# Will this change to a Trainium2 kernel pass its check?

The kernel runs 3 model parts in a row (f5, fnetb, gmlpl) on the 8 cores of one Trainium2 chip. It is written with Tile and Bass and kept as a source tree under src/, which a build step joins into one file. The check builds it, runs it in the instruction-level simulator with the race detector on, and compares the outputs with a reference. The source before the change passes.

## The change

~~~diff
--- a/src/common/consts.py
+++ b/src/common/consts.py
@@ -12,9 +12,8 @@
     stack = np.tile(np.eye(16, dtype=np.float32), (8, 1))
     return np.concatenate([eye, stack, swap, lower], axis=1)
 def order():
-    p = np.arange(128)
-    token = 32 * (p // 16) + p % 16
-    return np.stack([token, token + 16], axis=1).astype(np.float32), np.arange(256, dtype=np.float32)
+    token = 2 * np.arange(128)
+    return np.stack([token, token + 1], axis=1).astype(np.float32), np.arange(256, dtype=np.float32)
 class Consts:
     def __init__(self, arena, region):
         at = region.take
--- a/src/common/exchange.py
+++ b/src/common/exchange.py
@@ -14,8 +14,10 @@
     broadcast(cc, every[:, :, :], mine[:, :], slot, repeat="R p f -> S p R f")
 def scatter_columns(cc, every, mine, slot=0):
     broadcast(cc, every[:, :, :], mine[:, :], slot, rearrange="R p (S a) -> S p R a")
-def gather_halves(cc, every, mine, slot=0, block=False):
-    broadcast(cc, every[:, :, :], mine, slot, block, repeat="R (u q) f -> S (R q) u f", sizes={"q": 16})
+def gather_halves(cc, every, mine, slot=0):
+    broadcast(cc, every[:, :, :], mine, slot, repeat="R (u q) f -> S (R q) u f", sizes={"q": 16})
+def gather_pairs(cc, every, mine, slot=0):
+    broadcast(cc, every[:, :, :], mine, slot, repeat="R (q u) f -> S (R q) u f", sizes={"q": 16})
 def scatter_rows(cc, recv, part, slot=0):
     broadcast(cc, recv, part, slot, rearrange="R (S q) f -> S (R q) f")
 def engines(mask, n):
--- a/src/f5/config.py
+++ b/src/f5/config.py
@@ -5,6 +5,6 @@
 EPS = 1e-6
 SCALE = 0.125
 PER_CORE = D // CORES
-WARM_FIRST, WARM_TURN, WARM_MIX, WARM_NORM, WARM_TOKENS = 16, 24, 18, 9, 8
+WARM_FIRST, WARM_TURN, WARM_MIX, WARM_NORM, WARM_TOKENS = 16, 24, 18, 9, 12
 WARM_STEP = 5
 
--- a/src/f5/stages.py
+++ b/src/f5/stages.py
@@ -48,8 +48,6 @@
         with sections.open("vectors0", "pe act dve") as s:
             tables.turn(nc, arena, s, f, consts, 6)
             vectors.spread(nc, arena, s, f, consts)
-        with sections.open("rest", "pe dve") as s:
-            tail.rest(nc, arena, s, b, consts)
         keep_warm(nc, arena, sections, consts, 4, WARM_TOKENS)
         share_tokens(tc, cc, f.x0, [y[0:64, :] for y in b.y], 2)
         to_sibling(tc, cc, [[(f.xp[64:, 384 * h : 384 * h + 384], b.y[h][0:64, :]) for h in range(2)]])
--- a/src/fnetb/config.py
+++ b/src/fnetb/config.py
@@ -4,5 +4,5 @@
 KH = KD // 2
 EPS = 1e-6
 HALF_D = D // 2
-WARM_MIX, WARM_NORM, WARM_END, WARM_STEP, WARM_SHARE, WARM_SPREAD = 14, 3, 8, 4, 4, 5
+WARM_MIX, WARM_NORM, WARM_END, WARM_STEP, WARM_SHARE, WARM_SPREAD = (4, 14), 3, 8, 4, 4, 5
 
--- a/src/fnetb/stages.py
+++ b/src/fnetb/stages.py
@@ -1,11 +1,12 @@
 from src.common.exchange import open_to, share_tokens, stored_by_first, to_first, to_sibling
 from src.common.warm import Pulse, keep_warm
+from src.f5 import tail
 from src.fnetb import layer as fnet
 from src.fnetb import norm2, vectors
 from src.fnetb.config import WARM_END, WARM_MIX, WARM_SHARE, WARM_SPREAD, WARM_STEP
 from src.gmlpl import tables as gm_tables
 from src.gmlpl.loads import gmlp_loads
-from src.outputs import y0_moves, y0_shared
+from src.outputs import y0_moves, y0_sent, y0_shared
 def crossed(recv, part):
     return [(recv[0:64, :], part[64:, :]), (recv[64:, :], part[0:64, :])]
 def run(k, me):
@@ -16,21 +17,24 @@
     stream.together(vectors.load(f, ins, 1))
     stream.hold()
     stream.load(weights[1][:1])
-    stream.hold(2)
-    stream.load(weights[1][1:])
     for i in range(2):
-        y0 = (b.y0[:, :, :], b.y0_half[:, :, :], b.y0_rest[:, :, :]) if i == 0 else ()
-        with open_to(tc, *(r[:, :] for r in f.mixr), *y0, sems=5 if i == 0 else 3, tied=False) as cc:
+        with open_to(tc, *(r[:, :] for r in f.mixr), sems=3, tied=False, stream="pair") as cc:
             with sections.open(f"mixed{i}", "pe act dve") as s:
                 fnet.mixed(nc, arena, s, f, consts, i, stream)
-            keep_warm(nc, arena, sections, consts, 4, WARM_MIX)
+            if i == 0:
+                with sections.open("rest", "pe dve") as s:
+                    tail.rest(nc, arena, s, b, consts)
+                stream.hold()
+                stream.load(weights[1][1:])
+            keep_warm(nc, arena, sections, consts, 4, WARM_MIX[i])
             to_sibling(tc, cc, [crossed(f.mixr[h], f.mixp[h]) for h in range(2)])
-            if i == 0:
-                to_first(tc, cc, y0_moves(b), 3)
+        if i == 0:
+            with open_to(tc, b.y0[:, :, :], b.y0_half[:, :, :], b.y0_rest[:, :, :], sems=2, tied=False, stream="first") as cc:
+                to_first(tc, cc, y0_moves(b))
         with sections.open(f"fed{i}", "pe act dve pool") as s:
             fnet.fed(nc, arena, s, f, cols, consts, i, stream)
         keep_warm(nc, arena, sections, consts, 2, WARM_END)
-        with open_to(tc, *(r[:, :] for r in f.recv), sems=3, tied=False) as cc:
+        with open_to(tc, *(r[:, :] for r in f.recv), sems=3, tied=False, stream="pair") as cc:
             to_sibling(tc, cc, [crossed(f.recv[h], f.part[h]) for h in range(2)])
         if i == 1:
             with sections.open("masked", "dve pool") as s:
@@ -48,7 +52,9 @@
             with sections.open("vectors1", "pe act dve") as s:
                 vectors.spread(nc, arena, s, f, consts)
             keep_warm(nc, arena, sections, consts, 6, WARM_SPREAD)
+            stream.hold()
+            stored_by_first(tc, y0_shared(outs[0], f.x0))
             stream.hold(2)
             gmlp_loads(stream, g, own, ins, me)
-            stored_by_first(tc, y0_shared(outs[0], f.x0))
+            stored_by_first(tc, y0_sent(outs[0], b))
 
--- a/src/gmlpl/gate.py
+++ b/src/gmlpl/gate.py
@@ -5,7 +5,7 @@
 def constant_side(nc, arena, s, g, consts):
     for j in range(KF):
         out = arena.bank(1 + j, T)
-        nc.tensor.matmul(out, consts.ones[:, :], g.bpos[:, :], start=True, stop=False)
+        nc.tensor.matmul(out, consts.ones[:, :], g.bpos[:, :].rearrange("p (n u) -> p u n", u=2), start=True, stop=False)
         for u in range(KT):
             nc.tensor.matmul(out, g.bs[:, j * 128 : (j + 1) * 128], g.wpT[:, u, :], start=False, stop=False)
 def normed(nc, s, g, consts):
--- a/src/gmlpl/loads.py
+++ b/src/gmlpl/loads.py
@@ -5,13 +5,12 @@
     w = ins["gmlpl_w_in0"]
     for row in (g.bv, g.bpos, g.bout):
         stream.tc.nc.gpsimd.memset(row[:, :], 0.0)
-    wp = ins["gmlpl_w_pos0"].rearrange("(c u q) t -> u c q t", c=8, u=2)
-    bp = ins["gmlpl_b_pos0"].rearrange("(c u q) o -> o u c q", c=8, u=2)
+    wp = ins["gmlpl_w_pos0"].rearrange("(n u) t -> u n t", u=2)
     stream.together([(g.wp_rows[:, u, :], wp[u]) for u in range(2)])
     stream.load([(g.w_v[:, :, :], chunks(w[:, bass.ds(me * MINE + 3072, MINE)])), (g.w_u[:, :, :], chunks(w[:, bass.ds(me * MINE, MINE)]))])
     stream.load([(g.bv[0:1, :], ins["gmlpl_b_in0"][bass.ds(me * MINE + 3072, MINE)].unsqueeze(0))])
     stream.load([own.load("b_u", ins["gmlpl_b_in0"][bass.ds(me * MINE, MINE)])])
     stream.load([(dst[:, :], ins["gmlpl_" + n].partition_broadcast(128)) for n, dst in (("g_s0", g.gs), ("b_s0", g.bs))])
-    stream.together([(g.bpos[0:1, u * 128 : (u + 1) * 128], bp[:, u]) for u in range(2)])
+    stream.load([(g.bpos[0:1, :], ins["gmlpl_b_pos0"].rearrange("n o -> o n"))])
     stream.load([(g.w_out[:, :, :], chunks(ins["gmlpl_w_out0"])), (g.bout[0:1, :], ins["gmlpl_b_out0"].unsqueeze(0))])
 
--- a/src/gmlpl/stages.py
+++ b/src/gmlpl/stages.py
@@ -1,4 +1,4 @@
-from src.common.exchange import gather_columns, gather_halves, open_to, scatter_rows, stored_by_first, to_first
+from src.common.exchange import gather_columns, gather_pairs, open_to, scatter_rows, stored_by_first, to_first
 from src.common.warm import Pulse, keep_warm
 from src.fnetb import norm2
 from src.fnetb.config import WARM_STEP
@@ -6,16 +6,16 @@
 from src.gmlpl import norm as gm_norm
 from src.gmlpl import project as gm_project
 from src.gmlpl.config import WARM_PARTS
-from src.outputs import blocks_of, y0_sent
+from src.outputs import blocks_of
 def run(k):
     nc, tc, arena, sections, stream, consts, outs = k.nc, k.tc, k.arena, k.sections, k.stream, k.consts, k.outs
-    b, f, g, cols, own = k.b, k.f, k.g, k.cols, k.own
+    f, g, cols, own = k.f, k.g, k.cols, k.own
     with open_to(tc, g.xall[:, :, :]) as cc:
         with sections.open("own", "pe dve pool") as s:
             pulse = Pulse(nc, arena, s, consts, 0, WARM_STEP)
             ready = norm2.second_norm(nc, s, f, consts, 1, [g.xcat[:, 384 * h : 384 * h + 384] for h in range(2)], stream, pulse)
             gm_norm.own_rows(nc, s, g, consts, ready, pulse)
-        gather_halves(cc, g.xall, g.xn[:, :])
+        gather_pairs(cc, g.xall, g.xn[:, :])
     with open_to(tc, g.vall[:, :, :]) as cc:
         with sections.open("project", "pe act dve") as s:
             gm_project.run(nc, arena, s, g, cols, own, consts)
@@ -25,17 +25,18 @@
     with open_to(tc, g.recv0[:, :], g.recv1[:, :], sems=2) as cc:
         with sections.open("gate", "pe act dve pool") as s:
             gate.run(nc, arena, s, g, consts)
+        with sections.open("constants", "pe") as s:
             total.constant_side(nc, arena, s, g, consts)
         keep_warm(nc, arena, sections, consts, 4, WARM_PARTS)
         for u in range(2):
             scatter_rows(cc, g.recv[u][:, :], g.part[u][:, :], u)
+    stream.hold()
+    stored_by_first(tc, blocks_of(outs[1], g.y1, 2))
     with open_to(tc, g.y2[0][:, :], g.y2[1][:, :], sems=4) as cc:
         with sections.open("total", "pe act dve") as s:
-            total.run(nc, arena, s, g, consts)
-        stored_by_first(tc, y0_sent(outs[0], b))
-        stored_by_first(tc, blocks_of(outs[1], g.y1, 2))
+            total.run(nc, arena, s, g, consts, stream)
         for u in range(2):
             to_first(tc, cc, [(lambda r: g.y2[u][16 * r : 16 * r + 16, :], g.y[u][:, :])], 2 * u)
-    dst = outs[2].rearrange("(c u q) d -> u c q d", c=8, u=2)
+    dst = outs[2].rearrange("(n u) d -> u n d", u=2)
     stored_by_first(tc, [(dst[u], g.y2[u][:, :]) for u in range(2)], two=True)
 
--- a/src/gmlpl/tables.py
+++ b/src/gmlpl/tables.py
@@ -7,8 +7,7 @@
         ready = s.up("dve", nc.vector.scalar_tensor_tensor(rows, consts.index[:, :], consts.order[:, u : u + 1], rows, ALU.is_le, ALU.mult))
         s.wait(nc.gpsimd, ready)
         for v in range(KT):
-            src = rows.rearrange("t (c u q) -> t u c q", u=2, q=16)[:, v, :, :]
-            last = nc.gpsimd.tensor_copy(g.wp_turn[:, u, v * 128 : (v + 1) * 128].rearrange("t (c q) -> t c q", c=8), src)
+            last = nc.gpsimd.tensor_copy(g.wp_turn[:, u, v * 128 : (v + 1) * 128], rows.rearrange("t (n u) -> t u n", u=2)[:, v, :])
         s.up("pool", last)
     s.keep(g.wp_rows[:, :, :], g.wp_turn[:, :, :], consts.index[:, :], consts.order[:, :], by="dve pool")
 def token_weights(nc, arena, s, g, own, consts, bank):
--- a/src/gmlpl/total.py
+++ b/src/gmlpl/total.py
@@ -4,12 +4,14 @@
 def constant_side(nc, arena, s, g, consts):
     for u, _, out, at in places(arena):
         nc.tensor.matmul(out, consts.ones[:, 0:16], g.bout[:, at], start=True, stop=False)
-        last = nc.tensor.matmul(out, consts.eye[0:ROWS, 16 * u : 16 * u + 16], g.xcat[0:ROWS, at], start=False, stop=False)
+        last = nc.tensor.matmul(out, consts.eye[0:ROWS, u:ROWS:2], g.xcat[0:ROWS, at], start=False, stop=False)
     s.up("pe", last)
-    s.keep(g.bout[:, :], g.xcat[:, :], by="pe")
-def run(nc, arena, s, g, consts):
+    s.keep(g.bout[:, :], g.xcat[:, :], consts.all[:, :], consts.ones[:, :], *arena.banks(*range(4)), by="pe")
+def run(nc, arena, s, g, consts, stream):
     for u, h, out, at in places(arena):
         mark = s.up("pe", nc.tensor.matmul(out, consts.stack, g.recv[u][:, at], start=False, stop=True))
+        if u + h == 0:
+            stream.step(nc.tensor)
         engine, line = ((nc.scalar, "act"), (nc.vector, "dve"))[h]
         s.wait(engine, mark)
         move = engine.copy if h == 0 else engine.tensor_copy
~~~

## Review

This listing asks which files src/ holds, so that the stream and arena code behind the change can be located.

~~~text
$ wc -l src/*
    1 src/NAME
  206 src/build.py
   33 src/common/arena.py
   26 src/common/columns.py
   49 src/common/consts.py
   66 src/common/exchange.py
   25 src/common/norm.py
   26 src/common/pieces.py
   43 src/common/section.py
   28 src/common/stream.py
   21 src/common/warm.py
  112 src/f5/attention.py
    9 src/f5/config.py
   32 src/f5/ffn.py
   48 src/f5/front.py
   48 src/f5/ln1.py
   27 src/f5/loads.py
   44 src/f5/modulate.py
   32 src/f5/norm2.py
   31 src/f5/oproj.py
   39 src/f5/plan.py
   98 src/f5/project.py
   34 src/f5/rope.py
   56 src/f5/stages.py
   16 src/f5/tail.py
    7 src/fnetb/config.py
   29 src/fnetb/ffn.py
   22 src/fnetb/layer.py
   11 src/fnetb/loads.py
   28 src/fnetb/mix.py
   27 src/fnetb/norm1.py
   30 src/fnetb/norm2.py
   15 src/fnetb/partial.py
   27 src/fnetb/plan.py
   53 src/fnetb/stages.py
   15 src/fnetb/tables.py
   20 src/fnetb/vectors.py
    7 src/gmlpl/config.py
   51 src/gmlpl/gate.py
   16 src/gmlpl/loads.py
   19 src/gmlpl/norm.py
   17 src/gmlpl/plan.py
   50 src/gmlpl/project.py
   40 src/gmlpl/stages.py
   23 src/gmlpl/tables.py
   17 src/gmlpl/total.py
   16 src/main.py
   12 src/outputs.py
   40 src/schedule.py
 1742 total
~~~

The listing named src/common/stream.py with 28 lines. What do stream.hold, stream.load, stream.together and stream.step do, and which engine and counts do they use?

~~~text
$ cat -n src/common/stream.py | sed -n '1,28p'
1	RING = 8
2	class Stream:
3	    def __init__(self, tc):
4	        self.tc, self.n = tc, 0
5	        self.ring = [tc.alloc_semaphore(f"load_{i}") for i in range(RING)]
6	        self.pace, self.steps = tc.alloc_semaphore("pace"), 0
7	    def load(self, loads, queue=None):
8	        queue = queue or self.tc.nc.sync
9	        for dst, src in loads:
10	            sem = self.ring[self.n % RING]
11	            with self.tc.tile_critical(name=f"load_{self.n}", done={(sem, 16): [dst.tensor.ap()]}):
12	                queue.dma_start(out=dst, in_=src).then_inc(sem, 16)
13	            self.n += 1
14	    def together(self, loads, queue=None):
15	        sem = self.ring[self.n % RING]
16	        whole = {dst.tensor.name: dst.tensor.ap() for dst, _ in loads}
17	        with self.tc.tile_critical(name=f"load_{self.n}", done={(sem, 16 * len(loads)): list(whole.values())}):
18	            for dst, src in loads:
19	                (queue or self.tc.nc.sync).dma_start(out=dst, in_=src).then_inc(sem, 16)
20	        self.n += 1
21	    def step(self, engine):
22	        engine.nop().then_inc(self.pace, 1)
23	        self.steps += 1
24	    def hold(self, ahead=1):
25	        with self.tc.tile_critical(name=f"hold_{self.steps + ahead}", done={}):
26	            self.tc.nc.sync.wait_ge(self.pace, self.steps + ahead)
27	def chunks(w):
28	    return w.rearrange("(k p) n -> p k n", p=128)
~~~

Streams: hold waits on sync for pace at steps plus ahead (src/common/stream.py lines 24 to 26), step adds one on its engine. Open hazards: hold targets that no later step reaches, bank clashes of rest in mixed0, token order. Where do step and hold stand?

~~~text
$ grep -rnE '\.step\(|\.hold\(|stream\.steps|\.order\b|stream=|open_to\(|keep_warm\(|WARM_MIX|gather_halves' src
src/gmlpl/stages.py:1:from src.common.exchange import gather_columns, gather_halves, open_to, scatter_rows, stored_by_first, to_first
src/gmlpl/stages.py:13:    with open_to(tc, g.xall[:, :, :]) as cc:
src/gmlpl/stages.py:18:        gather_halves(cc, g.xall, g.xn[:, :])
src/gmlpl/stages.py:19:    with open_to(tc, g.vall[:, :, :]) as cc:
src/gmlpl/stages.py:23:    with open_to(tc, g.y1[:, :, :], sems=2, tied=False, stream="first") as cc:
src/gmlpl/stages.py:25:    with open_to(tc, g.recv0[:, :], g.recv1[:, :], sems=2) as cc:
src/gmlpl/stages.py:29:        keep_warm(nc, arena, sections, consts, 4, WARM_PARTS)
src/gmlpl/stages.py:32:    with open_to(tc, g.y2[0][:, :], g.y2[1][:, :], sems=4) as cc:
src/gmlpl/tables.py:7:        ready = s.up("dve", nc.vector.scalar_tensor_tensor(rows, consts.index[:, :], consts.order[:, u : u + 1], rows, ALU.is_le, ALU.mult))
src/gmlpl/tables.py:13:    s.keep(g.wp_rows[:, :, :], g.wp_turn[:, :, :], consts.index[:, :], consts.order[:, :], by="dve pool")
src/schedule.py:35:    k = SimpleNamespace(nc=nc, tc=tc, ins=ins, outs=outs, arena=arena, sections=sections, stream=stream, consts=consts, early=early, cols=cols,
src/common/warm.py:6:def keep_warm(nc, arena, sections, consts, bank, n, **where):
src/common/consts.py:25:        self.order = arena.place("order", at([128, 2], F32), [128, 2], F32)
src/common/consts.py:40:        return [(self.order[:, :], token[:, :]), (self.index[:, :], index[:].partition_broadcast(128))]
src/common/exchange.py:7:def open_to(tc, *outs, sems=1, tied=True, stream=None):
src/common/exchange.py:8:    with tc.collective(replica_groups=GROUP, shared_outs=list(outs), sems=sems, alternate_barrier_sems=not tied, stream=stream) as cc:
src/common/exchange.py:17:def gather_halves(cc, every, mine, slot=0, block=False):
src/fnetb/stages.py:5:from src.fnetb.config import WARM_END, WARM_MIX, WARM_SHARE, WARM_SPREAD, WARM_STEP
src/fnetb/stages.py:17:    stream.hold()
src/fnetb/stages.py:19:    stream.hold(2)
src/fnetb/stages.py:23:        with open_to(tc, *(r[:, :] for r in f.mixr), *y0, sems=5 if i == 0 else 3, tied=False) as cc:
src/fnetb/stages.py:26:            keep_warm(nc, arena, sections, consts, 4, WARM_MIX)
src/fnetb/stages.py:32:        keep_warm(nc, arena, sections, consts, 2, WARM_END)
src/fnetb/stages.py:33:        with open_to(tc, *(r[:, :] for r in f.recv), sems=3, tied=False) as cc:
src/fnetb/stages.py:41:            with open_to(tc, f.x1[:, :, :], sems=2) as cc:
src/fnetb/stages.py:50:            keep_warm(nc, arena, sections, consts, 6, WARM_SPREAD)
src/fnetb/stages.py:51:            stream.hold(2)
src/fnetb/mix.py:11:            stream.step(nc.tensor)
src/fnetb/config.py:7:WARM_MIX, WARM_NORM, WARM_END, WARM_STEP, WARM_SHARE, WARM_SPREAD = 14, 3, 8, 4, 4, 5
src/fnetb/layer.py:15:    stream.step(nc.vector)
src/fnetb/norm2.py:11:            stream.step(nc.vector)
src/f5/stages.py:1:from src.common.exchange import gather_halves, open_to, scatter_columns, share_tokens, to_sibling
src/f5/stages.py:4:from src.f5.config import D, WARM_MIX, WARM_TOKENS
src/f5/stages.py:12:    with open_to(tc, b.near[:, :, :]) as cc:
src/f5/stages.py:15:        gather_halves(cc, b.near, b.near_rows[:, :])
src/f5/stages.py:20:    with open_to(tc, b.mixR[:, :, :], b.far[:, :, :], sems=2) as cc:
src/f5/stages.py:22:        stream.hold()
src/f5/stages.py:26:        gather_halves(cc, b.far, b.far_rows[:, :], 1)
src/f5/stages.py:34:        stream.hold()
src/f5/stages.py:42:    keep_warm(nc, arena, sections, consts, 4, WARM_MIX)
(45 lines in all)
~~~

The grep showed steps at src/fnetb/mix.py line 11 (PE), layer.py line 15 (DVE) and norm2.py line 11 (DVE), with five of 45 lines cut. At which condition does mix.py step, and what banks does it use?

~~~text
$ cat -n src/fnetb/mix.py | sed -n '1,28p'
1	from src.fnetb import partial
2	from src.fnetb.config import HALF_D, KH, MINE, SLOTS
3	def over_tokens(nc, arena, s, f, x, stream):
4	    marks = []
5	    for k in range(KH):
6	        out = arena.bank(k, 2 * MINE)
7	        for j in range(SLOTS):
8	            last = nc.tensor.matmul(out, x[:, j, k * 128 : (k + 1) * 128], f.ct[:, j, :, :], start=j == 0, stop=j == SLOTS - 1)
9	        done = s.up("pe", last)
10	        if k == 0:
11	            stream.step(nc.tensor)
12	        if k % 2:
13	            s.wait(nc.vector, done)
14	            marks.append(s.up("dve", nc.vector.tensor_copy(f.uT[:, k, :], out)))
15	        else:
16	            s.wait(nc.scalar, done)
17	            marks.append(s.up("act", nc.scalar.copy(f.uT[:, k, :], out)))
18	    return marks
19	def over_features(nc, arena, s, f, x_own, marks):
20	    for h in range(2):
21	        at = slice(h * HALF_D, (h + 1) * HALF_D)
22	        out = arena.bank(6 + h, HALF_D)
23	        for k in range(KH):
24	            if h == 0:
25	                s.wait(nc.tensor, marks[k])
26	            for part, table in enumerate((f.cosd, f.sind)):
27	                last = nc.tensor.matmul(out, f.uT[:, k, part * MINE : (part + 1) * MINE], table[:, k, at], start=k + part == 0, stop=k == KH - 1 and part == 1)
28	        partial.leave(nc, s, f, h, out, s.up("pe", last), f.mixp, x_own)
~~~

The same grep put a DVE step at line 15 of src/fnetb/layer.py. In which function does it stand?

~~~text
$ cat -n src/fnetb/layer.py | sed -n '1,22p'
1	from src.common.norm import Norm
2	from src.common.warm import Pulse, warm
3	from src.fnetb import ffn, mix, norm1, partial
4	from src.fnetb.config import EPS, WARM_NORM, WARM_STEP
5	def mixed(nc, arena, s, f, consts, i, stream):
6	    x, x_own = f.x[i], (f.xp, f.x2)[i]
7	    mix.over_features(nc, arena, s, f, x_own, mix.over_tokens(nc, arena, s, f, x, stream))
8	    s.keep(x_own[:, :], f.z[:, :], by="dve")
9	    s.keep(x[:, :, :], f.ct[:, :, :, :], f.uT[:, :, :], f.cosd[:, :, :], f.sind[:, :, :], *arena.banks(0, 2, 6), by="pe act dve")
10	def fed(nc, arena, s, f, cols, consts, i, stream):
11	    norm = Norm(nc, s, EPS, f.stats[:, :, :], f.mv[:, :], f.rstd[:, :], consts.minus_half[:, :])
12	    pulse = Pulse(nc, arena, s, consts, 2, WARM_STEP)
13	    for h in range(2):
14	        partial.arrive(nc, s, f, h, f.mixr, norm, pulse)
15	    stream.step(nc.vector)
16	    warm(nc, arena, consts, 2, WARM_NORM)
17	    marks, res = norm1.first_norm(nc, arena, s, f, cols, consts, i, norm)
18	    hidden = ffn.up(nc, arena, s, f, cols, i, marks)
19	    ffn.down(nc, arena, s, f, i, hidden, res)
20	    s.keep(f.xT[:, :, :], *f.up[i].all(), *f.down[i].all(), f.hT[:, :, :], cols.cols[:, :], consts.all[:, :], *arena.banks(*range(8)), by="pe act dve")
21	    s.keep(f.z[:, :], f.zn[:, :], f.res[:, :], f.stats[:, :, :], f.mv[:, :], f.rstd[:, :], f.nbias[:, :], f.ga[:, :], f.bab[:, :],
22	           f.mixr[0][:, :], f.mixr[1][:, :], consts.minus_half[:, :], by="act dve pool")
~~~

The same grep put a DVE step at line 11 of src/fnetb/norm2.py. How many steps does second_norm make per call, and on what condition?

~~~text
$ cat -n src/fnetb/norm2.py | sed -n '1,30p'
1	from concourse import mybir
2	from src.common.norm import Norm
3	from src.fnetb import partial
4	from src.fnetb.config import EPS, HALF_D
5	ALU = mybir.AluOpType
6	def second_norm(nc, s, f, consts, i, out16, stream, pulse):
7	    norm = Norm(nc, s, EPS, f.stats2[:, :, :], f.mv2[:, :], f.rstd2[:, :], consts.minus_half[:, :])
8	    for h in range(2):
9	        partial.arrive(nc, s, f, h, f.recv, norm, pulse)
10	        if h == 1:
11	            stream.step(nc.vector)
12	    norm.finish()
13	    centred = []
14	    for h in range(2):
15	        at = slice(h * HALF_D, (h + 1) * HALF_D)
16	        centred.append(s.up("dve", nc.vector.scalar_tensor_tensor(f.z[:, at], f.z[:, at], f.mv2[:, 0:1], f.gb[:, at], ALU.subtract, ALU.mult)))
17	    pulse(centred[0])
18	    s.wait(nc.vector, norm.ready)
19	    for h in range(2):
20	        at = slice(h * HALF_D, (h + 1) * HALF_D)
21	        s.wait(nc.vector, centred[h])
22	        last = s.up("dve", nc.vector.scalar_tensor_tensor(out16[h], f.z[:, at], f.rstd2[:, :], f.bb[:, at], ALU.mult, ALU.add), *((out16[h],) if i == 0 else ()))
23	        if h == 0:
24	            pulse(last)
25	    s.keep(f.recv[0][:, :], f.recv[1][:, :], f.stats2[:, :, :], f.mv2[:, :], f.rstd2[:, :], consts.minus_half[:, :], f.z[:, :], f.gb[:, :], f.bb[:, :], by="dve pool")
26	    return last
27	def residual(nc, s, f):
28	    s.wait(nc.gpsimd, s.up("pool", nc.gpsimd.tensor_scalar(f.x2[:, :], f.z[:, :], f.rstd2[:, :], None, ALU.mult)))
29	    s.up("pool", nc.gpsimd.tensor_tensor(f.x2[:, :], f.x2[:, :], f.bb[:, :], ALU.add), f.x2[:, :])
30	    s.keep(f.z[:, :], f.rstd2[:, :], f.bb[:, :], by="pool")
~~~

The change moves tail.rest out of src/f5/stages.py to a section behind mixed0 in fnetb. What does rest in src/f5/tail.py run?

~~~text
$ cat -n src/f5/tail.py | sed -n '1,16p'
1	from src.common.norm import Norm
2	from src.common.warm import Pulse
3	from src.f5 import ffn, norm2, oproj
4	from src.f5.config import EPS, OWN, WARM_STEP
5	def run(nc, arena, s, b, consts, cols, stream):
6	    norm = Norm(nc, s, EPS, b.stats[0:OWN, 0, :, :], b.mv[0:OWN, 0, :], b.rstd[0:OWN, 0, :], consts.minus_half[0:OWN, :])
7	    pulse = Pulse(nc, arena, s, consts, 4, WARM_STEP)
8	    ready = oproj.project_out(nc, arena, s, b, consts, norm, stream, pulse)
9	    marks = norm2.second_norm(nc, arena, s, b, consts, norm, ready, pulse)
10	    hidden = ffn.up(nc, arena, s, b, cols, marks)
11	    s.at(hidden[-1], *arena.banks(2, 4, 6))
12	    ffn.down(nc, arena, s, b, consts, ffn.READ_BY_FNET, {0: ready[0], 384: ready[1]}, hidden)
13	    s.keep(b.mixR[:, :, :], *b.w_up.all(), b.xn1[:, :], b.h2T[:, :, :], b.x_own[:, :], b.mod[:, :], cols.cols[:, :], consts.all[:, :], by="pe act dve")
14	    s.keep(b.stats[:, :, :, :], b.mv[:, :, :], b.rstd[:, :, :], b.nbias[:, :, :], consts.minus_half[:, :], by="pe act dve pool")
15	def rest(nc, arena, s, b, consts):
16	    ffn.down(nc, arena, s, b, consts, ffn.REST, {})
~~~

Line 35 of src/schedule.py builds the namespace k that the stages take. Moved rest holds b tensors live longer, so memory placement decides. In what order are the buffers placed and the stages run?

~~~text
$ cat -n src/schedule.py | sed -n '1,40p'
1	from types import SimpleNamespace
2	from concourse import mybir
3	from src.common.arena import F32, Arena, Region
4	from src.common.columns import Columns
5	from src.common.consts import Consts
6	from src.common.section import Sections
7	from src.common.stream import Stream
8	from src.f5 import stages as f5
9	from src.f5.plan import Buffers
10	from src.fnetb import loads
11	from src.fnetb import stages as fnetb
12	from src.fnetb.plan import Buffers as FnetBuffers
13	from src.gmlpl import stages as gmlpl
14	from src.gmlpl.plan import Buffers as GmlpBuffers
15	ORDERED = (mybir.EngineType.PE, mybir.EngineType.Activation, mybir.EngineType.DVE, mybir.EngineType.Pool, mybir.EngineType.SP)
16	K = 1024
17	ZONES = dict(ffn=(0, 64 * K), fnet=(64 * K, 54 * K), proj=(118 * K, 16 * K), front=(134 * K, 49 * K), f5=(183 * K, 15 * K + 512), small=(198 * K + 512, 512), const=(199 * K, 5 * K), ct=(204 * K, 2 * K), act=(158 * K, 25 * K))
18	def run(tc, ins, outs):
19	    nc = tc.nc
20	    ins = {k: v[(slice(None),) * len(v.shape)] for k, v in ins.items()}
21	    outs = [v[:, :] for v in outs]
22	    arena = Arena(nc, 206 * K)
23	    const = Region(*ZONES["const"])
24	    consts = Consts(arena, const)
25	    early = Columns(arena, const, "early", [("b_mod", 48), ("b_q", 1), ("b_k", 1), ("b_v", 1)])
26	    parts = [(f"{v}_a{i}", 6) for i in (0, 1) for v in "gb"]
27	    cols = Columns(arena, const, "vectors", parts + [("g_g", 8), ("g_b", 8), ("b_up", 16), ("b_up0", 12), ("b_up1", 12)])
28	    own = Columns(arena, const, "own", [("b_u", 3)])
29	    b = Buffers(arena, ZONES)
30	    f = FnetBuffers(arena, ZONES)
31	    g = GmlpBuffers(arena, ZONES, 36 * K)
32	    sections, stream = Sections(tc), Stream(tc)
33	    scratch = nc.dram_tensor("gate_rows", [48, 128], F32)
34	    weights = [loads.weights(f, ins, i) for i in range(2)]
35	    k = SimpleNamespace(nc=nc, tc=tc, ins=ins, outs=outs, arena=arena, sections=sections, stream=stream, consts=consts, early=early, cols=cols,
36	                        own=own, b=b, f=f, g=g, weights=weights, scratch=scratch)
37	    with tc.manual_schedule(engines=set(ORDERED)):
38	        me = f5.run(k)
39	        fnetb.run(k, me)
40	        gmlpl.run(k)
~~~

Rest uses b tensors whose offsets are set in the f5 plan. At which offsets does src/f5/plan.py place y0, y0_half, y0_rest, mixR and the weights that rest reads?

~~~text
$ cat -n src/f5/plan.py | sed -n '1,39p'
1	from src.common.arena import BF16, F32, Region
2	from src.common.pieces import Cols, Rows
3	from src.f5.config import D, E, FF, KD, KF, KT, OWN, T
4	class Buffers:
5	    def __init__(self, arena, zones):
6	        def lay(region, **tensors):
7	            for name, (shape, dtype) in tensors.items():
8	                setattr(self, name, arena.place("f5_" + name, region.take(shape, dtype), shape, dtype))
9	        def rest(region):
10	            return Region(region.next, region.end - region.next)
11	        region = Region(*zones["ffn"])
12	        self.w_up = Cols(arena, region, "f5_w_up", [128, KD, FF], 4)
13	        self.w_down = Rows(arena, region, "f5_w_down", [128, KF, D], 4)
14	        self.w_o = Rows(arena, Region(*zones["proj"]), "f5_w_o", [128, KD, D], 2)
15	        front = Region(*zones["front"])
16	        lay(front, wq=([128, KD, 128], BF16), wk=([128, KD, 128], BF16), wv=([128, KD, 128], BF16), hT=([128, KD, T], BF16))
17	        region = rest(front)
18	        self.x = Rows(arena, region, "f5_x", [128, KT, D], KT)
19	        lay(region, w_near=([128, 2 * D], BF16), w_far=([128, 4 * D], BF16))
20	        lay(rest(front), qcos=([128, T], BF16), kcos=([128, T], BF16), qsin=([128, T], BF16), ksin=([128, T], BF16),
21	            q0=([128, T], BF16), q1=([128, T], BF16), k0=([128, T], BF16), k1=([128, T], BF16),
22	            v=([128, KT, 2, E + 1], BF16), pT=([128, 2, KT, T // 2], BF16),
23	            mix=([128, KT, 128], BF16), mixT=([128, T], BF16), mixR=([128, KD, OWN], BF16))
24	        lay(rest(front), hidT=([128, KF, OWN], BF16), y_a=([OWN, 384], BF16), y_b=([OWN, 384], BF16), y_rest=([OWN, 256], BF16))
25	        self.y = (self.y_a, self.y_b)
26	        lay(Region(*zones["front"]), rows=([128, 2 * D], BF16), x1=([OWN, D], F32), xn1=([OWN, D], BF16), h2T=([128, KD, OWN], BF16))
27	        lay(Region(*zones["f5"]), y0=([32, 8, 768], BF16))
28	        lay(Region(zones["fnet"][0] + 46 * 1024, 8 * 1024), y0_half=([64, 8, 384], BF16))
29	        lay(Region(*zones["front"]), y0_rest=([OWN, 8, 256], BF16))
30	        lay(Region(zones["front"][0] + 42 * 1024, 2048), junk=([128, D], BF16))
31	        lay(Region(zones["front"][0] + 47 * 1024, 2048), near=([128, 1, 128], F32), far=([128, 2, 128], F32),
32	            stats6=([128, KT, 2, 6], F32), mv6=([128, KT, 2], F32), rstd6=([128, KT, 1], F32), nbias6=([128, KT, 1], F32))
33	        lay(Region(zones["fnet"][0] + 4096, 3072), cos2=([128, KT, 128], BF16), sin2=([128, KT, 128], BF16))
34	        lay(Region(zones["f5"][0] + 6 * 1024, 1024), near_rows=([16, 128], F32), far_rows=([32, 128], F32))
35	        lay(Region(*zones["f5"]), cs=([128, 2, KT, 32], BF16), cosT=([128, T], BF16), sinT=([128, T], BF16), near_part=([128, 16], F32), far_part=([128, 32], F32), cond=([1, 128], BF16), half=([128, 1], F32),
36	            x_own=([OWN, D], BF16), gates=([OWN, 2, D], F32),
37	            nbias=([128, 3, 1], F32), mod=([128, 48], F32), modT=([48, 128], F32),
38	            silu=([128, 1], F32), silu16=([128, 1], BF16), stats=([128, 3, 2, 6], F32), mv=([128, 3, 2], F32),
39	            rstd=([128, 3, 1], F32), negmax16=([128, 2 * KT], BF16), rsum=([128, 3, 1], F32))
~~~

The f tensors may share bytes with b tensors now read later. At which offsets does src/fnetb/plan.py place mixp, mixr, part, recv and the others?

~~~text
$ cat -n src/fnetb/plan.py | sed -n '1,27p'
1	from src.common.arena import BF16, F32, Region
2	from src.common.pieces import Cols, Rows
3	from src.fnetb.config import D, HALF_D, HALF_FF, KD, KF, KH, MINE, SLOTS
4	class Buffers:
5	    def __init__(self, arena, zones):
6	        def lay(region, **tensors):
7	            for name, (shape, dtype) in tensors.items():
8	                setattr(self, name, arena.place("fn_" + name, region.take(shape, dtype), shape, dtype))
9	        first, second = Region(*zones["fnet"]), Region(*zones["ffn"])
10	        lay(first, cosd=([128, KH, D], BF16), sind=([128, KH, D], BF16))
11	        self.up = [Cols(arena, region, f"fn_up{i}", [128, KD, HALF_FF], 2) for i, region in enumerate((first, second))]
12	        self.down = [Rows(arena, region, f"fn_down{i}", [128, KF, D], 2) for i, region in enumerate((first, second))]
13	        lay(Region(zones["f5"][0], 4096), ct_rows=([128, 2, SLOTS * 128], BF16), ct_turn=([128, 2, SLOTS, 128], BF16))
14	        lay(Region(*zones["proj"]), rows=([128, 5 * D], BF16), ga=([128, D], BF16), gb=([128, D], BF16), bb=([128, D], BF16))
15	        lay(Region(*zones["act"]), x0=([128, SLOTS, HALF_D], BF16), mixp0=([128, HALF_D], BF16), mixp1=([128, HALF_D], BF16),
16	            mixr0=([128, HALF_D], BF16), mixr1=([128, HALF_D], BF16), uT=([128, KH, 2 * MINE], BF16), z=([128, D], F32), zn=([128, D], BF16),
17	            xT=([128, KD, MINE], BF16), hT=([128, KF, MINE], BF16), part0=([128, HALF_D], BF16), part1=([128, HALF_D], BF16),
18	            recv0=([128, HALF_D], BF16), recv1=([128, HALF_D], BF16), res=([128, D], F32))
19	        lay(Region(*zones["front"]), _y0=([128, 2 * HALF_FF], BF16), x2=([128, D], F32), bab=([128, D], F32), _free=([128, D], F32),
20	            nx16_0=([128, HALF_D], BF16), nx16_1=([128, HALF_D], BF16), xp=([128, D], BF16), x1=([128, SLOTS, HALF_D], BF16))
21	        self.nx16 = (self.nx16_0, self.nx16_1)
22	        lay(Region(*zones["small"]), stats=([128, 2, 6], F32), mv=([128, 2], F32), rstd=([128, 1], F32), nbias=([128, 1], F32),
23	            stats2=([128, 2, 6], F32), mv2=([128, 2], F32), rstd2=([128, 1], F32))
24	        self.ct = arena.place("fn_ct", zones["ct"][0], [128, SLOTS, 2, MINE], BF16)
25	        self.x = (self.x0, self.x1)
26	        self.mixp, self.mixr = (self.mixp0, self.mixp1), (self.mixr0, self.mixr1)
27	        self.part, self.recv = (self.part0, self.part1), (self.recv0, self.recv1)
~~~

Rest is one ffn.down over ffn.REST (src/f5/tail.py lines 15 and 16), while mixed keeps *arena.banks(0, 2, 6) (src/fnetb/layer.py line 9). Which banks and weights does ffn.down in src/f5/ffn.py use?

~~~text
$ cat -n src/f5/ffn.py | sed -n '1,32p'
1	from concourse import mybir
2	from src.f5.config import D, KD, KF, OWN
3	from src.f5.oproj import gated, rows_times
4	ACTF = mybir.ActivationFunctionType
5	READ_BY_FNET, REST = ((0, 0, 384), (1, 384, 768)), ((0, 768, 1024),)
6	def up(nc, arena, s, b, cols, marks):
7	    hidden = []
8	    for g in range(4):
9	        out = arena.bank(4 + g, 4 * OWN)
10	        for j in range(4):
11	            f, dst = 4 * g + j, out[:, j * OWN : (j + 1) * OWN]
12	            for k in range(KD):
13	                if f == 0:
14	                    s.wait(nc.tensor, marks[k])
15	                last = nc.tensor.matmul(dst, b.w_up.at(k, f * 128, (f + 1) * 128), b.h2T[:, k, :], start=k == 0, stop=k == KD - 1)
16	        s.wait(nc.scalar, s.up("pe", last))
17	        for j in range(4):
18	            f = 4 * g + j
19	            gelu = nc.scalar.activation(b.hidT[:, f, :], out[:, j * OWN : (j + 1) * OWN], ACTF.Gelu_apprx_tanh, bias=cols.col("b_up", f))
20	        hidden.append(s.up("act", gelu))
21	    return hidden
22	def down(nc, arena, s, b, consts, pieces, free, hidden=None):
23	    bias = b.rows[:, D : 2 * D]
24	    for bank, first, last in pieces:
25	        out = arena.bank(bank, last - first, rows=OWN)
26	        wait = (lambda k: k % 4 == 0 and s.wait(nc.tensor, hidden[k // 4])) if first == 0 else None
27	        s.wait(nc.tensor, free.get(first))
28	        ins = rows_times(nc, out, slice(first, last), lambda k: b.hidT[:, k, :], lambda k: b.w_down[k], KF, bias, consts.ones, wait)
29	        s.wait(nc.vector, s.up("pe", ins))
30	        y = (*b.y, b.y_rest)[first // 384][:, :]
31	        gated(nc, s, y, out, b.gates[:, 1, first:last], b.x1[:, first:last], (y,))
32	    s.keep(b.hidT[:, :, :], *b.w_down.all(), b.rows[:, :], consts.ones[:, :], b.x1[:, :], b.gates[:, :, :], *arena.banks(0, 1), by="pe dve")
~~~

Rest reads b.w_down, b.rows and b.gates, sums in bank 0 and writes y_rest from it, src/f5/ffn.py lines 22 to 32. The change splits total.constant_side out of the gate section into a section of its own, which leaves the open accumulation in the banks that places gives. Which banks does places in src/gmlpl/total.py name, and what does run keep?

~~~text
$ cat -n src/gmlpl/total.py | sed -n '1,17p'
1	from src.gmlpl.config import KT, ROWS
2	def places(arena):
3	    return [(u, h, arena.bank(2 * u + h, 512, rows=16), slice(h * 512, (h + 1) * 512)) for u in range(KT) for h in range(2)]
4	def constant_side(nc, arena, s, g, consts):
5	    for u, _, out, at in places(arena):
6	        nc.tensor.matmul(out, consts.ones[:, 0:16], g.bout[:, at], start=True, stop=False)
7	        last = nc.tensor.matmul(out, consts.eye[0:ROWS, 16 * u : 16 * u + 16], g.xcat[0:ROWS, at], start=False, stop=False)
8	    s.up("pe", last)
9	    s.keep(g.bout[:, :], g.xcat[:, :], by="pe")
10	def run(nc, arena, s, g, consts):
11	    for u, h, out, at in places(arena):
12	        mark = s.up("pe", nc.tensor.matmul(out, consts.stack, g.recv[u][:, at], start=False, stop=True))
13	        engine, line = ((nc.scalar, "act"), (nc.vector, "dve"))[h]
14	        s.wait(engine, mark)
15	        move = engine.copy if h == 0 else engine.tensor_copy
16	        s.up(line, move(g.y[u][:, at], out), g.y[u][:, :])
17	    s.keep(g.recv[0][:, :], g.recv[1][:, :], consts.all[:, :], *arena.banks(*range(4)), by="pe act dve")
~~~

Pace targets come out in order: S+1 and S+2 before, then S+4, S+5 and S+7 with S the count at fnetb's start. The token order is the same 2n plus u in the proposed order, masks, loads, eye slice and output. A limit on the paired gather stays open. Does the changed kernel pass the check?

## Verdict

1. The change moves rest after mixed0, opens y0 later in a block of its own on the stream "first", which the y1 block uses too, stores y0 and y1 earlier behind holds, and pairs gMLP tokens as 2n+u.
2. Bytes: rest reads b.rows (134K-138K), x1 (138K-142K), gates, hidT and w_down (32K-64K). mixed0 writes uT, z and mixp from 161K up. y0, y0_rest and weights[1][1:] overlay rest's inputs but stand behind rest in program order.
3. Banks: mixed keeps 0, 2 and 6, rest keeps 0 and 1, constants keeps 0 to 3, the warm runs after rest and after constants use 4. Closed.
4. Pace: with S the count at fnetb's start, mixed0, fed0, norm 0, mixed1, fed1, norm 1 and total give S+1 to S+7. The holds need S+1, S+2, S+4, S+5 and S+7. The last waits for the first matmul of total, which reads g.recv from the scatter; the load of g.bout stands ahead of this hold. Closed.
5. Collectives: 5 slots before, 3+2 now; the slot allocator was not read.
6. Values: order, wp load, turn, bpos, gather, eye step slice and output use 2n+u; row 2q+u of source core R lands at partition 16R+q, plane u. Closed.
7. The greatest risk is open: whether the einops broadcast accepts source partitions stepping by two. It likely encodes, so the change likely passes.

Forecast: passes.

## The check

~~~text
tile_stack_f5_fnetb_gmlpl.py: 47 modules, 1590 lines
Relative error of output 0 in the simulator: 2.421e-03
Relative error of output 1 in the simulator: 4.587e-03
Relative error of output 2 in the simulator: 6.136e-03
1 passed
~~~

## What the pass rests on

The check passed, with relative errors up to 6.136e-03, so the paired gather that stood open is accepted. The new hold ahead of the y1 store has its matching step in total.run alone among the changed lines. Does the kernel stop once that step is gone?

The hold before the y1 store in src/gmlpl/stages.py makes SP wait until pace counts S+7, with S the count at the start of fnetb. The new step in total.run on PE is the seventh after mixed0, fed0, norm 0, mixed1, fed1 and norm 1. Without it the count stays at S+6, so SP should wait for ever on pace, and the y1 store and whatever else is queued behind it on SP should never be issued.

~~~diff
--- a/src/gmlpl/total.py
+++ b/src/gmlpl/total.py
@@ -10,8 +10,6 @@
 def run(nc, arena, s, g, consts, stream):
     for u, h, out, at in places(arena):
         mark = s.up("pe", nc.tensor.matmul(out, consts.stack, g.recv[u][:, at], start=False, stop=True))
-        if u + h == 0:
-            stream.step(nc.tensor)
         engine, line = ((nc.scalar, "act"), (nc.vector, "dve"))[h]
         s.wait(engine, mark)
         move = engine.copy if h == 0 else engine.tensor_copy
~~~

Deadlock of the run in the simulator is likely: SP should wait on the semaphore pace for a value one above its final count. The build likely succeeds, since the hold is an opaque wait.

~~~text
tile_stack_f5_fnetb_gmlpl.py: 47 modules, 1588 lines
E   concourse.bass_interp.DeadlockException: Deadlock detected!
Core 2 deadlocked waiting for Sem119 (pace), sem=8 is_ge 9 in I-6653
Core 2 deadlocked waiting for Sem97 (barrier_Pool_Activation_PE_DVE_SP_release), sem=0 is_ge 1 in I-12597
Core 2 deadlocked waiting for Sem97 (barrier_Pool_Activation_PE_DVE_SP_release), sem=0 is_ge 1 in I-12595
Core 2 deadlocked waiting for Sem97 (barrier_Pool_Activation_PE_DVE_SP_release), sem=0 is_ge 1 in I-12599
Core 2 deadlocked waiting for Sem96 (barrier_Pool_Activation_PE_DVE_SP_gather), sem=3 is_ge 4 in I-12603
(cores stuck: [0, 1, 2, 3, 4, 5, 6, 7]; every core's waits and its program are in check.log)
1 failed
~~~

## Why

In the changed src/gmlpl/stages.py, stream.hold() stands before the y1 store and makes the sync queue wait on semaphore pace for one count more than the steps traced so far. The change adds the matching step in src/gmlpl/total.py, on the tensor engine after the first matmul of total.run. With it the check passed. With just that step removed, all eight cores were stuck in the run; core 2 waited on pace at 8 for at least 9. This isolates the pairing of this hold and step. The runs do not isolate the move of tail.rest, the "first" and "pair" streams or the 2n+u token order.

To carry away: in these runs, the kernel passed where each hold's pace count had a step to reach it, and deadlocked where the last hold's step was missing.

Read before the verdict: src/common/stream.py:1-28, src/fnetb/mix.py:1-28, src/fnetb/layer.py:1-22, src/fnetb/norm2.py:1-30, src/f5/tail.py:1-16, src/schedule.py:1-40, src/f5/plan.py:1-39, src/fnetb/plan.py:1-27, src/f5/ffn.py:1-32, src/gmlpl/total.py:1-17.
